# Will this change to a Trainium2 kernel pass its check?

The kernel runs 3 model parts in a row (wavlm, owsm, tinymoe) on the 8 cores of one Trainium2 chip. It is written with Tile and Bass and kept as a source tree under src/, which a build step joins into one file. The check builds it, runs it in the instruction-level simulator with the race detector on, and compares the outputs with a reference. The source before the change passes.

## The change

~~~diff
--- a/src/common/matmul.py
+++ b/src/common/matmul.py
@@ -7,17 +7,18 @@
 def transpose(nc, out, in_, ident):
     return nc.tensor.transpose(out, in_, ident)
 def affine(nc, engine, out, in_, scale=None, bias=None):
+    tensor = nc.gpsimd if engine == "pool" else nc.vector
     if engine == "act":
         if scale is None and bias is None:
             nc.scalar.copy(out, in_)
         else:
             nc.scalar.activation(out, in_, ACT.Identity, bias=0.0 if bias is None else bias, scale=1.0 if scale is None else scale)
     elif scale is None and bias is None:
-        nc.vector.tensor_copy(out, in_)
+        tensor.tensor_copy(out, in_)
     elif bias is None:
-        nc.vector.tensor_scalar(out, in_, scale, None, ALU.mult)
+        tensor.tensor_scalar(out, in_, scale, None, ALU.mult)
     elif scale is None:
-        nc.vector.tensor_scalar(out, in_, bias, None, ALU.add)
+        tensor.tensor_scalar(out, in_, bias, None, ALU.add)
     else:
-        nc.vector.tensor_scalar(out, in_, scale, bias, ALU.mult, ALU.add)
+        tensor.tensor_scalar(out, in_, scale, bias, ALU.mult, ALU.add)
 
--- a/src/common/rowblock.py
+++ b/src/common/rowblock.py
@@ -11,7 +11,7 @@
     for q in range(STEPS):
         for k in range(kt):
             arrived = transpose(nc, ps[k // 2][:, k % 2, q, :], received[:, q, k : kt * 128 : kt], ctx["ident"][:])
-    for k in range(kt):
-        affine(nc, "act" if k % 8 in (1, 4, 6) else "dve", out[:, k, :], ps[k // 2][:, k % 2, :, :].rearrange("p q t -> p (q t)"))
+    for i, pair in enumerate(ps):
+        affine(nc, "act" if i % 2 else "dve", out[:, 2 * i : 2 * i + 2, :], pair[:].rearrange("p k q t -> p k (q t)"))
     return arrived
 
--- a/src/owsm/constants.py
+++ b/src/owsm/constants.py
@@ -48,7 +48,7 @@
 def folded_gains(ctx):
     nc = ctx.nc
     scale_rows(nc, "dve", ctx["o_win"][:], gain(ctx, "g_g")[1])
-    scale_rows(nc, "act", ctx["o_wqkv"][:].rearrange("p i k n -> p k i n"), gain(ctx, "g_a")[1])
+    scale_rows(nc, "pool", ctx["o_wqkv"][:].rearrange("p i k n -> p k i n"), gain(ctx, "g_a")[1])
 def folded_mid_gain(ctx):
     scale_rows(ctx.nc, "dve", ctx["o_wmup"][:], gain(ctx, "g_m")[1])
 
--- a/src/owsm/mlp.py
+++ b/src/owsm/mlp.py
@@ -18,5 +18,5 @@
 def down(ctx):
     md = ctx.new("o_md")
     first = lambda: ctx.exchange.send(ctx["o_md0"][:], md[0:16, 0, :], STACK)
-    rows.partial(ctx, md, ctx["o_mdr"], ctx["o_hid"], ctx["o_wmdown"], ctx.arena.banks(6, 7, 0, 1), first)
+    rows.partial(ctx, md, ctx["o_mdr"], ctx["o_hid"], ctx["o_wmdown"], ctx.arena.banks(4, 5, 0, 1), first)
 
--- a/src/schedule.py
+++ b/src/schedule.py
@@ -43,14 +43,14 @@
     mixout.widen(ctx)
     consts.keep_warm(ctx, 7, 3)
     z, chunks = mixout.project(ctx, z)
-    w_loads.third(ctx, stream, ctx.mix_arrived)
+    w_loads.third(ctx, stream, ctx.spread)
     o_loads.weights(ctx, stream)
     consts.keep_warm(ctx, 7, 7)
     mixout.first_norm(ctx, z, chunks)
     mixout.residual(ctx)
     ffn.up(ctx, 1)
     constants.columns(ctx)
-    rows = ffn.down(ctx, 1, 6)
+    rows = ffn.down(ctx, 1, (6, 7), (2, 3))
     ffn.second_norm(ctx, 1, rows)
 def owsm(ctx, stream):
     ctx.exchange.open(EARLY, 9)
@@ -90,29 +90,30 @@
     x2 = merge.begin(ctx)
     merge.total(ctx, x2)
     norm_mid.run(ctx, x2)
-    ffn.second_norm(ctx, 0, ffn.down(ctx, 0, 4))
-    w_handover.send(ctx, 0)
+    rows = ffn.down(ctx, 0, (4, 5), (6, 7))
     mlp.up(ctx)
     t_loads.cache(ctx, stream, "k", ctx.mid_arrived)
     t_loads.weights(ctx, stream)
     turned = norm.begin(ctx)
     mlp.down(ctx)
+    ffn.second_norm(ctx, 0, rows)
+    w_handover.send(ctx, 0)
     cache.turn(ctx, ctx.arena.banks(3, 4), range(0, 8))
-    return turned
-def tinymoe(ctx, stream, turned):
+    y1 = o_handover.begin(ctx, (6, 7))
+    return turned, y1
+def tinymoe(ctx, stream, turned, y1):
     norm.turned_input(ctx, turned)
     t_loads.cache(ctx, stream, "v", ctx.first_arrived)
     t_loads.out_weight(ctx, stream)
     norm.scaled(ctx)
     ps = qkv.project(ctx)
     factor = norm.rms(ctx)
-    norm.rows(ctx)
+    o_handover.total(ctx, y1)
     qkv.rotate(ctx, ps, factor)
     qkv.spread(ctx)
     t_attention.scores(ctx)
     t_attention.softmax(ctx)
-    y1 = o_handover.begin(ctx, (5, 6))
-    o_handover.total(ctx, y1)
+    norm.rows(ctx)
     w_handover.store(ctx, 0)
     t_attention.mix(ctx)
     output.partial(ctx)
@@ -125,5 +126,5 @@
     with ctx.tc.manual_schedule(engines=ORDERED):
         consts.build(ctx)
         wavlm(ctx, stream)
-        tinymoe(ctx, stream, owsm(ctx, stream))
+        tinymoe(ctx, stream, *owsm(ctx, stream))
 
--- a/src/tinymoe/attention.py
+++ b/src/tinymoe/attention.py
@@ -5,7 +5,7 @@
 def scores(ctx):
     nc, qbd, kt, ident = ctx.nc, ctx["t_qbd"], ctx["t_kt"], ctx["ident"]
     s = ctx.arena.bank(1, (ROWS, CACHE), F32, "s")
-    own = ctx.arena.bank(7, (ROWS, 1), F32, "own")
+    own = ctx.arena.bank(5, (ROWS, 1), F32, "own")
     for n in range(PAIRS):
         q = qbd[:, ROWS * n : ROWS * (n + 1)]
         nc.tensor.matmul(own[:], q, ctx["t_knew"][:, n : n + 1], start=n == 0, stop=n == PAIRS - 1)
--- a/src/tinymoe/norm.py
+++ b/src/tinymoe/norm.py
@@ -32,10 +32,10 @@
     rstd(ctx, factor, factor, EPS, 1.0 / DIM)
     return factor
 def rows(ctx):
-    nc, x2, x, ident = ctx.nc, ctx["o_x2r"], ctx.new("t_x"), ctx["ident"][0:SEQS, 0:SEQS]
+    nc, x2, x, ident = ctx.nc, ctx["o_x2r"], ctx.new("t_x"), ctx["ident"][:, 0:SEQS]
     for n, cols in enumerate(COLS):
         row = ctx.arena.bank(3 + n, (SEQS, 512), F32, "x")
-        pairs = [(ctx["ones"][0:1, 0:SEQS], ctx["o_bmdown"][:, cols])] + [(ident, x2[0:SEQS, i, cols]) for i in range(2)]
+        pairs = [(ctx["ones"][0:1, 0:SEQS], ctx["o_bmdown"][:, cols])] + [(ident, x2[:, i, cols]) for i in range(2)]
         accumulate(nc, row[:], [*pairs, (ctx["fold16"][:], ctx["o_md0"][:, cols])])
         nc.scalar.copy(x[:, cols], row[:])
 
--- a/src/wavlm/ffn.py
+++ b/src/wavlm/ffn.py
@@ -17,20 +17,21 @@
             for k in range(KT):
                 nc.tensor.matmul(ps[:, i, :], ctx["w_wup"][:, k, units], x1t[:, k, g, :], start=False, stop=last and k == KT - 1, skip_group_check=True)
         nc.scalar.activation(hid[:, PER_BANK * b : PER_BANK * (b + 1), :], ps[:], ACT.Gelu_apprx_tanh)
-def down(ctx, g, bank):
+def down(ctx, g, banks, row_banks):
     nc, hid, x1, zt = ctx.nc, ctx[f"w_hid{g}"], ctx["w_x1"], ctx.new(f"w_zt{g}")
-    rows = [ctx.arena.bank(2 + i, (HALF, CHUNK), F32, "z2") for i in range(2)]
+    rows = [ctx.arena.bank(b, (HALF, CHUNK), F32, "z2") for b in row_banks]
     for ps, cols in zip(rows, CHUNKS):
-        accumulate(nc, ps[:], [(ctx["ident"][:, HALF * g : HALF * (g + 1)], x1[:, i, cols]) for i in range(2)], stop=False)
-    ps = ctx.arena.bank(bank, (128, DT, HALF), F32, "zt")
+        pairs = [(ctx["ident"][:, HALF * g : HALF * (g + 1)], x1[:, i, cols]) for i in range(2)]
+        accumulate(nc, ps[:], [*pairs, (ctx["ones"][0:1, 0:HALF], ctx["w_bdown"][:, cols])], stop=False)
+    half = DT // 2
+    turned = [ctx.arena.bank(b, (128, half, HALF), F32, "zt") for b in banks]
     for c in range(HT):
         w = ctx[f"w_wdown{c // 6}"][:, c % 6, :]
         for d in range(DT):
-            nc.tensor.matmul(ps[:, d, :], w[:, 128 * d : 128 * (d + 1)], hid[:, c, :], start=c == 0 and d == 0,
-                             stop=c == HT - 1 and d == DT - 1, skip_group_check=True)
-    half = DT // 2
+            nc.tensor.matmul(turned[d // half][:, d % half, :], w[:, 128 * d : 128 * (d + 1)], hid[:, c, :], start=c == 0 and d % half == 0,
+                             stop=c == HT - 1 and d % half == half - 1, skip_group_check=True)
     for i, engine in enumerate(("dve", "act")):
-        affine(nc, engine, zt[:, half * i : half * (i + 1), :], ps[:, half * i : half * (i + 1), :])
+        affine(nc, engine, zt[:, half * i : half * (i + 1), :], turned[i][:])
     for d in range(DT):
         cols = slice(128 * (d % half), 128 * (d % half + 1))
         nc.tensor.matmul(rows[d // half][:, cols], zt[:, d, :], ctx["ident"][:], start=False, stop=d % half == half - 1)
--- a/src/wavlm/loads.py
+++ b/src/wavlm/loads.py
@@ -2,7 +2,7 @@
 from src.common.toeplitz import relative
 from src.common.vecs import Columns
 from src.wavlm.config import BIAS_WIDTH, BLOCK, HEADS, HT, KT, REL, TT, ZERO
-FREE = ("g_a", "b_a", "b_down", "g_m", "b_m", "b_o")
+FREE = ("g_a", "b_a", "g_m", "b_m", "b_o")
 def by_partition(w, kt=KT):
     return w[:, :].rearrange("(p k) n -> p k n", k=kt)
 def first(ctx, stream):
@@ -14,7 +14,7 @@
     stream.load("w_wq", by_partition(ins["wavlm_w_q"]))
     stream.load("w_wk", by_partition(ins["wavlm_w_k"]))
     stream.flush("qk")
-    ctx.w_cols = Columns(ctx, stream, "w_rows", "w_cols", [(k, ins[f"wavlm_{k}"]) for k in ("b_q", "b_k", "g_a", "b_a")])
+    ctx.w_cols = Columns(ctx, stream, "w_rows", "w_cols", [(k, ins[f"wavlm_{k}"]) for k in ("b_q", "b_k")])
     up_bias = ins["wavlm_b_up"][:].rearrange("(b p r) -> p b r", p=128, r=2)
     stream.load("w_bup", up_bias, lambda t: t[:].rearrange("p (b r) -> p b r", r=2))
     stream.flush("columns")
@@ -33,6 +33,7 @@
     ctx.nc.gpsimd.memset(ctx.new("w_free")[:], 0.0)
     for i, key in enumerate(FREE):
         stream.load("w_free", ins[f"wavlm_{key}"][:].unsqueeze(0), lambda t, i=i: t[0:1, i, :])
+    stream.load("w_bdown", ins["wavlm_b_down"][:].unsqueeze(0))
     stream.flush("out")
     up = ins["wavlm_w_up"][:, :].rearrange("(k p) n -> p k n", p=128)
     for k in range(0, KT, 2):
--- a/src/wavlm/mixout.py
+++ b/src/wavlm/mixout.py
@@ -1,7 +1,6 @@
 from src.common.ctx import ALU, BF16, F32
-from src.common.fold import split
 from src.common.matmul import accumulate, affine, transpose
-from src.common.norm import normalise, normalise_halves, row_stats, rstd
+from src.common.norm import row_stats, rstd
 from src.wavlm.config import CHUNK, EPS, HALF, KT, TT
 def turn_mix(ctx):
     nc, mixr, mixt = ctx.nc, ctx["w_mixr"], ctx.new("w_mixt")
@@ -9,24 +8,24 @@
     for c, ps in enumerate(tiles):
         for j in range(TT):
             ctx.mix_arrived = transpose(nc, ps[:, j, :], mixr[:, j, 96 * c : 96 * (c + 1)], ctx["ident"][:])
-    for c, ps in enumerate(tiles):
+    for c, (engine, ps) in enumerate(zip(("dve", "act"), tiles)):
         src = ps[:].rearrange("p j (g i a) -> p g i a j", g=2, i=4)
         dst = mixt[:, c, :, :].rearrange("p i (g a j) -> p g i a j", g=2, j=TT)
         for g in range(2):
-            affine(nc, "act" if g else "dve", dst[:, g], src[:, g])
+            affine(nc, engine, dst[:, g], src[:, g])
 def widen(ctx):
     nc, wide, free, first = ctx.nc, [ctx.new("w_widea"), ctx.new("w_widem")], ctx["w_free"], ctx["first"]
     banks = ctx.arena.banks(0, 1, 5, 6)
-    for i, rows in enumerate(((0,), (1, 2), (3,), (4,))):
+    for i in range(4):
         for cols in CHUNKS:
             ps = banks.take((128, CHUNK), F32, "wide")
-            accumulate(nc, ps[:], [(first[:], free[:, r, cols]) for r in rows])
+            ctx.spread = nc.tensor.matmul(ps[:], first[:], free[:, i, cols], start=True, stop=True)
             affine(nc, "act" if i % 2 else "dve", wide[i // 2][:, i % 2, cols], ps[:])
 CHUNKS = [slice(CHUNK * i, CHUNK * (i + 1)) for i in range(2)]
 def begin(ctx):
     z = [ctx.arena.bank(2 + i, (128, CHUNK), F32, "z") for i in range(2)]
     for ps, cols in zip(z, CHUNKS):
-        pairs = [(ctx["ident"][:], ctx["w_xown"][:, cols]), (ctx["first"][:], ctx["w_free"][:, 5, cols])]
+        pairs = [(ctx["ident"][:], ctx["w_xown"][:, cols]), (ctx["first"][:], ctx["w_free"][:, 4, cols])]
         accumulate(ctx.nc, ps[:], pairs, stop=False)
     return z
 def project(ctx, z):
@@ -37,25 +36,22 @@
         accumulate(nc, ps[:], pairs, start=False)
     return [ps[:] for ps in z], chunks
 def first_norm(ctx, z, chunks):
-    nc, small = ctx.nc, ctx.new("w_small")
+    nc, small, wide, t, x1 = ctx.nc, ctx.new("w_small"), ctx["w_widea"], ctx.new("w_t"), ctx.new("w_x1")
     stats = row_stats(nc, small, z, slice(0, 128))
     r = small[:, 40:41]
     rstd(ctx, r, stats[:, 1:2], EPS)
-    n, n32 = ctx.new("w_n"), ctx.new("w_n32")
-    normalise_halves(nc, small[:, 42:43], [n[:, c] for c in chunks], z, stats[:, 0:1], r)
-    x1t = ctx.new("w_x1t")
-    ps = ctx.arena.bank(4, (128, KT, 128), BF16, "x1t")
+    for ps, cols in zip(z, chunks):
+        nc.vector.scalar_tensor_tensor(t[:, cols], ps, stats[:, 0:1], wide[:, 0, cols], ALU.subtract, ALU.mult)
+    nc.vector.scalar_tensor_tensor(x1[:, 0, :], t[:], r, wide[:, 1, :], ALU.mult, ALU.add)
+    x1t, half = ctx.new("w_x1t"), KT // 2
+    banks = [ctx.arena.bank(b, (128, half, 128), BF16, "x1t") for b in (4, 6)]
     for k in range(KT):
-        transpose(nc, ps[:, k, :], n[:, 128 * k : 128 * (k + 1)], ctx["ident"][:])
+        transpose(nc, banks[k // half][:, k % half, :], x1[:, 0, 128 * k : 128 * (k + 1)], ctx["ident"][:])
     for g in (1, 0):
-        for k in range(KT):
-            dst, src = x1t[:, k, g, :], ps[:, k, HALF * g : HALF * (g + 1)]
-            affine(nc, "act" if k % 2 else "dve", dst, src, ctx.w_cols.col("g_a", k), ctx.w_cols.col("b_a", k))
-    for ps, cols in zip(z, chunks):
-        normalise(nc, n32[:, cols], ps, stats[:, 0:1], r)
+        for i, (engine, ps) in enumerate(zip(("dve", "act"), banks)):
+            affine(nc, engine, x1t[:, half * i : half * (i + 1), g, :], ps[:, :, HALF * g : HALF * (g + 1)])
 def residual(ctx):
-    nc, x1, n32, wide = ctx.nc, ctx.new("w_x1"), ctx["w_n32"], ctx["w_widea"]
-    nc.vector.tensor_tensor(n32[:], n32[:], wide[:, 0, :], ALU.mult)
-    nc.vector.tensor_tensor(n32[:], n32[:], wide[:, 1, :], ALU.add)
-    split(nc, x1[:, 0, :], x1[:, 1, :], n32[:])
+    nc, t, x1 = ctx.nc, ctx["w_t"], ctx["w_x1"]
+    nc.vector.scalar_tensor_tensor(t[:], t[:], ctx["w_small"][:, 40:41], ctx["w_widea"][:, 1, :], ALU.mult, ALU.add)
+    nc.vector.tensor_tensor(x1[:, 1, :], t[:], x1[:, 0, :], ALU.subtract)
 
--- a/src/wavlm/plan.py
+++ b/src/wavlm/plan.py
@@ -10,8 +10,8 @@
         Buf("w_wk", (128, KT, SLICE), BF16, "w_load", "w_qkv"),
         Buf("w_wv", (128, KT, SLICE), BF16, "w_load", "w_qkv"),
         Buf("w_bv", (128, SLICE), BF16, "w_load", "w_qkv"),
-        Buf("w_rows", (64, 128), BF16, "w_load", "w_qkv"),
-        Buf("w_cols", (128, 64), F32, "w_load", "w_up"),
+        Buf("w_rows", (8, 128), BF16, "w_load", "w_qkv"),
+        Buf("w_cols", (128, 8), F32, "w_load", "w_qkv"),
         Buf("w_bup", (128, HT), BF16, "w_load", "w_qkv"),
         Buf("w_bupt", (HT, 128), BF16, "w_qkv", "w_hand"),
         Buf("w_rel", (128, HEADS, REL), BF16, "w_load", "w_attn"),
@@ -28,13 +28,13 @@
         Buf("w_wo", (96, 8, DIM), BF16, "w_load", "w_out"),
         Buf("w_xown", (128, DIM), BF16, "w_load", "w_out"),
         Buf("w_mixt", (96, 2, 4, 128), BF16, "w_out", "w_out"),
-        Buf("w_n", (128, DIM), BF16, "w_out", "w_out"),
-        Buf("w_n32", (128, DIM), F32, "w_out", "w_up"),
+        Buf("w_t", (128, DIM), F32, "w_out", "w_up"),
         Buf("w_small", (128, 64), F32, "w_out", "w_up"),
-        Buf("w_x1", (128, 2, DIM), BF16, "w_up", "o_mid"),
+        Buf("w_x1", (128, 2, DIM), BF16, "w_out", "o_mid"),
         Buf("w_x1t", (128, KT, 2, HALF), BF16, "w_out", "w_hand"),
-        Buf("w_free", (128, 6, DIM), BF16, "w_load", "w_out"),
-        Buf("w_widea", (128, 2, DIM), F32, "w_out", "w_up"),
+        Buf("w_free", (128, 5, DIM), BF16, "w_load", "w_out"),
+        Buf("w_bdown", (1, DIM), BF16, "w_load", "o_mid"),
+        Buf("w_widea", (128, 2, DIM), BF16, "w_out", "w_up"),
         Buf("w_widem", (128, 2, DIM), BF16, "w_out", "o_mid"),
         Buf("w_wup", (128, KT, HIDDEN), BF16, "w_load", "w_hand"),
         *(Buf(f"w_wdown{i}", (128, 6, DIM), BF16, "w_out", "o_mid") for i in range(4)),
~~~

## Review

The diff reorders calls in src/schedule.py, moves PSUM banks in ffn.down, mlp.down and attention.scores, and changes the handle passed to w_loads.third. This look, from the schedule hunks, asks in what order the steps of owsm and tinymoe are issued and which of them stand between the two halves of the second WavLM feed-forward.

~~~text
$ cat -n src/schedule.py | sed -n '52,130p'
52	    constants.columns(ctx)
53	    rows = ffn.down(ctx, 1, 6)
54	    ffn.second_norm(ctx, 1, rows)
55	def owsm(ctx, stream):
56	    ctx.exchange.open(EARLY, 9)
57	    gate.clear_pads(ctx)
58	    constants.own_rows(ctx)
59	    products = constants.bias_products(ctx)
60	    norm_in.normalise_own(ctx)
61	    ffn.up(ctx, 0)
62	    constants.folded_sums(ctx, *products)
63	    constants.folded_gains(ctx)
64	    t_loads.tables(ctx)
65	    norm_in.turn(ctx)
66	    local_in.gate(ctx)
67	    local_in.product_half(ctx)
68	    o_attention.queries_keys(ctx)
69	    w_handover.send(ctx, 1)
70	    gate.norm_gate(ctx)
71	    o_attention.values(ctx)
72	    work = o_attention.start(ctx)
73	    between = {0: lambda: gate.turn(ctx), 1: lambda: gate.convolve(ctx, 0), 2: lambda: gate.convolve(ctx, 1),
74	               5: lambda: o_attention.send_head(ctx, 0)}
75	    for i in work.steps:
76	        work.step(i)
77	        between.get(i, lambda: None)()
78	    o_attention.send_head(ctx, 1)
79	    ctx.exchange.close()
80	    output.clear(ctx)
81	    ctx.exchange.open(LATE, 14, "late")
82	    constants.folded_mid_gain(ctx)
83	    branch.local_out(ctx)
84	    merge.convolve(ctx, 1)
85	    consts.keep_warm(ctx, 7, 3)
86	    branch.attention_out(ctx)
87	    merge.convolve(ctx, 0)
88	    merge.project(ctx)
89	    w_handover.store(ctx, 1)
90	    x2 = merge.begin(ctx)
91	    merge.total(ctx, x2)
92	    norm_mid.run(ctx, x2)
93	    ffn.second_norm(ctx, 0, ffn.down(ctx, 0, 4))
94	    w_handover.send(ctx, 0)
95	    mlp.up(ctx)
96	    t_loads.cache(ctx, stream, "k", ctx.mid_arrived)
97	    t_loads.weights(ctx, stream)
98	    turned = norm.begin(ctx)
99	    mlp.down(ctx)
100	    cache.turn(ctx, ctx.arena.banks(3, 4), range(0, 8))
101	    return turned
102	def tinymoe(ctx, stream, turned):
103	    norm.turned_input(ctx, turned)
104	    t_loads.cache(ctx, stream, "v", ctx.first_arrived)
105	    t_loads.out_weight(ctx, stream)
106	    norm.scaled(ctx)
107	    ps = qkv.project(ctx)
108	    factor = norm.rms(ctx)
109	    norm.rows(ctx)
110	    qkv.rotate(ctx, ps, factor)
111	    qkv.spread(ctx)
112	    t_attention.scores(ctx)
113	    t_attention.softmax(ctx)
114	    y1 = o_handover.begin(ctx, (5, 6))
115	    o_handover.total(ctx, y1)
116	    w_handover.store(ctx, 0)
117	    t_attention.mix(ctx)
118	    output.partial(ctx)
119	    y2 = output.begin(ctx)
120	    o_handover.store(ctx)
121	    output.finish(ctx, y2)
122	    ctx.exchange.close()
123	def run(ctx):
124	    stream = Stream(ctx)
125	    with ctx.tc.manual_schedule(engines=ORDERED):
126	        consts.build(ctx)
127	        wavlm(ctx, stream)
128	        tinymoe(ctx, stream, owsm(ctx, stream))
~~~

mlp.up, norm.begin and mlp.down would now stand between ffn.down(ctx, 0, (4, 5), (6, 7)) and its second_norm, so the rows in banks 6 and 7 stay live across them. This look, from the mlp.py hunk, asks which banks mlp.up takes, and in what order the tensor engine reaches them.

~~~text
$ cat -n src/owsm/mlp.py | sed -n '1,22p'
1	from src.common import rowblock
2	from src.common.ctx import ACT, F32
3	from src.common.exchange import STACK
4	from src.owsm import rows
5	from src.owsm.config import KT, TOKENS
6	from src.owsm.constants import B_MUP
7	def up(ctx):
8	    nc, h2, hid = ctx.nc, ctx.new("o_h2"), ctx.new("o_hid")
9	    ctx.mid_arrived = rowblock.turn(ctx, h2, ctx["o_n2r"], KT, (0, 1, 2, 3))
10	    banks = [ctx.arena.bank(4 + i, (128, TOKENS), F32, "mup") for i in range(2)]
11	    for k in range(KT):
12	        for i, ps in enumerate(banks):
13	            nc.tensor.matmul(ps[:], ctx["o_wmup"][:, k, 128 * i : 128 * (i + 1)], h2[:, k, :], start=k == 0, stop=k == KT - 1)
14	    for i, ps in enumerate(banks):
15	        bias = ctx["o_bcols"][:, B_MUP + i : B_MUP + i + 1]
16	        nc.scalar.activation(hid[:, i, :], ps[:], ACT.Silu, bias=bias)
17	    nc.scalar.preload_act_table(ACT.Exp)
18	def down(ctx):
19	    md = ctx.new("o_md")
20	    first = lambda: ctx.exchange.send(ctx["o_md0"][:], md[0:16, 0, :], STACK)
21	    rows.partial(ctx, md, ctx["o_mdr"], ctx["o_hid"], ctx["o_wmdown"], ctx.arena.banks(6, 7, 0, 1), first)
~~~

Lines 9 to 10 answer it: mlp.up turns through banks 0 to 3 and holds mup in banks 4 and 5, so 6 and 7 are untouched there. This look, from the rowblock.py hunk and that call, asks the shape of each PSUM tile in rowblock.turn, the type of its elements, and whether a pair always holds two k values for the new merged copies.

~~~text
$ cat -n src/common/rowblock.py | sed -n '1,20p'
1	from src.common.ctx import BF16
2	from src.common.exchange import STACK
3	from src.common.matmul import affine, transpose
4	STEPS = 3
5	def gather(ctx, received, rows):
6	    for q in range(STEPS):
7	        ctx.exchange.send(received[:, q, :], rows(q), STACK)
8	def turn(ctx, out, received, kt, banks):
9	    nc = ctx.nc
10	    ps = [ctx.arena.bank(b, (128, 2, STEPS, 128), BF16, "rows") for b in banks]
11	    for q in range(STEPS):
12	        for k in range(kt):
13	            arrived = transpose(nc, ps[k // 2][:, k % 2, q, :], received[:, q, k : kt * 128 : kt], ctx["ident"][:])
14	    for k in range(kt):
15	        affine(nc, "act" if k % 8 in (1, 4, 6) else "dve", out[:, k, :], ps[k // 2][:, k % 2, :, :].rearrange("p q t -> p (q t)"))
16	    return arrived
~~~

The mlp.py lines show bank numbers passed to arena.bank and arena.banks, but not what happens to a bank still in use. This look, from those calls and the bank hunks, asks for every bank request in src, with its numbers and tile name, so that the new numbers can be set against their neighbours.

~~~text
$ grep -rnE 'arena\.banks?\(|rowblock\.(turn|[a-z]+)\(|banks\.take\(' src
src/tinymoe/norm.py:10:    ps = ctx.arena.bank(2, (128, KT, SEQS), F32, "xt")
src/tinymoe/norm.py:28:    ps = ctx.arena.bank(1, (SEQS, 1), F32, "ss")
src/tinymoe/norm.py:37:        row = ctx.arena.bank(3 + n, (SEQS, 512), F32, "x")
src/tinymoe/output.py:10:        ps = ctx.arena.bank((0, 5, 6)[n], (SEQS, 512), F32, "part")
src/tinymoe/output.py:16:    out = [ctx.arena.bank(1 + n, (SEQS, 512), F32, "y2") for n in range(len(COLS))]
src/tinymoe/attention.py:7:    s = ctx.arena.bank(1, (ROWS, CACHE), F32, "s")
src/tinymoe/attention.py:8:    own = ctx.arena.bank(7, (ROWS, 1), F32, "own")
src/tinymoe/attention.py:34:    ps, pt = ctx.arena.bank(2, (128, KEYS, ROWS), BF16, "pt"), ctx.new("t_pt")
src/tinymoe/attention.py:38:    vx, vps = ctx.new("t_vx"), ctx.arena.bank(3, (ROWS, HEAD), F32, "vx")
src/tinymoe/attention.py:41:    o = ctx.arena.bank(4, (HEAD, ROWS), F32, "o")
src/tinymoe/cache.py:8:        ps = banks.take((128, KEYS, 128), BF16, "kt")
src/tinymoe/qkv.py:5:    ps = ctx.arena.bank(0, (SEQS, QKV), F32, "qkv")
src/tinymoe/qkv.py:24:    ps = ctx.arena.bank(2, (128, GROUP + 1, SEQS), BF16, "qkt")
src/wavlm/project.py:6:    banks = ctx.arena.banks(0, 1, 2, 3)
src/wavlm/project.py:7:    tiles = [banks.take((128, TT, 128), BF16, "xt") for k in range(4)]
src/wavlm/project.py:16:            ps = banks.take((128, TT, 128), BF16, "xt")
src/wavlm/project.py:22:    banks = ctx.arena.banks(4, 5, 6, 7)
src/wavlm/project.py:24:    ps = ctx.arena.bank(6, (HT, 128), BF16, "bup")
src/wavlm/project.py:30:            ps = banks.take((hi - lo, 512), F32, name)
src/wavlm/project.py:40:        ps = banks.take((128, SLICE), F32, "v")
src/wavlm/mixout.py:8:    tiles = [ctx.arena.bank(c, (96, TT, 128), BF16, "mixt") for c in range(2)]
src/wavlm/mixout.py:19:    banks = ctx.arena.banks(0, 1, 5, 6)
src/wavlm/mixout.py:22:            ps = banks.take((128, CHUNK), F32, "wide")
src/wavlm/mixout.py:27:    z = [ctx.arena.bank(2 + i, (128, CHUNK), F32, "z") for i in range(2)]
src/wavlm/mixout.py:47:    ps = ctx.arena.bank(4, (128, KT, 128), BF16, "x1t")
src/wavlm/attention.py:15:    banks = ctx.arena.banks(0, 1, 2), ctx.arena.banks(3, 4), ctx.arena.banks(5, 6)
src/wavlm/ffn.py:11:        ps = ctx.arena.bank(bank, (128, PER_BANK, HALF), F32, "up")
src/wavlm/ffn.py:22:    rows = [ctx.arena.bank(2 + i, (HALF, CHUNK), F32, "z2") for i in range(2)]
src/wavlm/ffn.py:25:    ps = ctx.arena.bank(bank, (128, DT, HALF), F32, "zt")
src/schedule.py:100:    cache.turn(ctx, ctx.arena.banks(3, 4), range(0, 8))
src/common/arena.py:43:        return self.arena.bank(bank, shape, dtype, name)
src/common/vecs.py:19:        ps = self.ctx.arena.bank(bank, (128, n), BF16, "cols")
src/common/consts.py:43:    ps = ctx.arena.bank(bank, (128, 512), F32, "warm")
src/common/rowblock.py:10:    ps = [ctx.arena.bank(b, (128, 2, STEPS, 128), BF16, "rows") for b in banks]
src/common/attend.py:18:        self.s[i] = s = self.s_banks.take((128, self.keys), F32, "s")
src/common/attend.py:25:        ps = self.t_banks.take((128, self.kt, 128), BF16, "pt")
src/common/attend.py:31:        o = self.o_banks.take((128, 65), F32, "o")
src/owsm/handover.py:10:        ps = ctx.arena.bank(b, (OWN, 512), F32, "y1")
src/owsm/norm_in.py:13:    rowblock.gather(ctx, ctx["o_nr"], lambda q: n[1 + q : HALF : TILES, :])
src/owsm/norm_in.py:15:    ctx.rows_arrived = rowblock.turn(ctx, ctx.new("o_h"), ctx["o_nr"], KT, (0, 1, 2, 3))
(63 lines in all)
~~~

Line 10 answers the shape: each pair tile is (128, 2, 3, 128) BF16, and lines 11 to 13 fill both k. The grep printed 40 of its 63 lines, with src/common/arena.py line 43 the wrapper, and left the reuse of a bank unanswered. This look, from that line, asks what arena.bank does when the bank's former tile is still in use, and how Buf lifetimes become offsets.

~~~text
$ cat -n src/common/arena.py | sed -n '1,80p'
1	from dataclasses import dataclass
2	from concourse import bass, mybir
3	SBUF_BYTES = 190 * 1024
4	BANK_BYTES = 2048
5	ALIGN = 64
6	@dataclass(frozen=True)
7	class Buf:
8	    name: str
9	    shape: tuple
10	    dtype: object
11	    first: str
12	    last: str
13	    @property
14	    def bytes(self):
15	        n = mybir.dt.size(self.dtype)
16	        for d in self.shape[1:]:
17	            n *= d
18	        return -(-n // ALIGN) * ALIGN
19	def pack(bufs, stages):
20	    at = {s: i for i, s in enumerate(stages)}
21	    placed, offsets = [], {}
22	    order = sorted(bufs, key=lambda b: (-(at[b.last] - at[b.first] + 1) * b.bytes, b.name))
23	    for b in order:
24	        lo, hi = at[b.first], at[b.last]
25	        assert lo <= hi, b
26	        busy = sorted((o, o + n) for o, n, f, l in placed if f <= hi and lo <= l)
27	        off = 0
28	        for start, end in busy:
29	            if off + b.bytes <= start:
30	                break
31	            off = max(off, end)
32	        placed.append((off, b.bytes, lo, hi))
33	        offsets[b.name] = off
34	    top = max(o + n for o, n, _, _ in placed)
35	    assert top <= SBUF_BYTES, f"the SBUF plan needs {top} bytes"
36	    return offsets
37	class Banks:
38	    def __init__(self, arena, ids):
39	        self.arena, self.ids, self.k = arena, list(ids), 0
40	    def take(self, shape, dtype, name):
41	        bank = self.ids[self.k % len(self.ids)]
42	        self.k += 1
43	        return self.arena.bank(bank, shape, dtype, name)
44	class Arena:
45	    def __init__(self, tc, bufs, stages):
46	        self.bufs = {b.name: b for b in bufs}
47	        assert len(self.bufs) == len(bufs), "two buffers of one name"
48	        self.offsets = pack(bufs, stages)
49	        self.tc, self.count = tc, 0
50	        self.sbuf = tc.sbuf_pool(name="arena", bufs=1)
51	        self.psum = tc.psum_pool(name="banks", bufs=1)
52	    def __enter__(self):
53	        self.sb_pool = self.sbuf.__enter__()
54	        self.ps_pool = self.psum.__enter__()
55	        return self
56	    def __exit__(self, *exc):
57	        self.psum.__exit__(*exc)
58	        self.sbuf.__exit__(*exc)
59	    def tile(self, name):
60	        b = self.bufs[name]
61	        return self.sb_pool.tile(list(b.shape), b.dtype, name=name, offset=self.offsets[name])
62	    def bank(self, bank, shape, dtype, name):
63	        self.count += 1
64	        return self.ps_pool.tile(list(shape), dtype, name=f"{name}_{self.count}", offset=bank * BANK_BYTES)
65	    def banks(self, *ids):
66	        return Banks(self, ids)
~~~

Lines 51 and 62 to 64 answer it: one PSUM pool, each bank request a new tile at offset bank * 2048, with no check in arena itself. Open: rows in 6 and 7 until second_norm, SBUF of second_norm past its stage, norm.rows moved later. This look, from the ffn.py hunk, asks which tiles second_norm reads and makes.

~~~text
$ cat -n src/wavlm/ffn.py | sed -n '1,56p'
1	from src.common.ctx import ACT, ALU, BF16, F32
2	from src.common.matmul import accumulate, affine
3	from src.common.norm import row_stats, rstd
4	from src.wavlm.config import CHUNK, DT, EPS, HALF, HT, KT
5	from src.wavlm.mixout import CHUNKS
6	UP_BANKS = (0, 1, 5)
7	PER_BANK = HT // len(UP_BANKS)
8	def up(ctx, g):
9	    nc, x1t, hid = ctx.nc, ctx["w_x1t"], ctx.new(f"w_hid{g}")
10	    for b, bank in enumerate(UP_BANKS):
11	        ps = ctx.arena.bank(bank, (128, PER_BANK, HALF), F32, "up")
12	        slots = ctx["ident"][0:HT, PER_BANK * b : PER_BANK * (b + 1)].unsqueeze(2).to_broadcast([HT, PER_BANK, HALF])
13	        nc.tensor.matmul(ps[:], ctx["w_bupt"][:], slots, start=True, stop=False, skip_group_check=True)
14	        for i in range(PER_BANK):
15	            c, last = PER_BANK * b + i, i == PER_BANK - 1
16	            units = slice(256 * (c // 2) + c % 2, 256 * (c // 2 + 1), 2)
17	            for k in range(KT):
18	                nc.tensor.matmul(ps[:, i, :], ctx["w_wup"][:, k, units], x1t[:, k, g, :], start=False, stop=last and k == KT - 1, skip_group_check=True)
19	        nc.scalar.activation(hid[:, PER_BANK * b : PER_BANK * (b + 1), :], ps[:], ACT.Gelu_apprx_tanh)
20	def down(ctx, g, bank):
21	    nc, hid, x1, zt = ctx.nc, ctx[f"w_hid{g}"], ctx["w_x1"], ctx.new(f"w_zt{g}")
22	    rows = [ctx.arena.bank(2 + i, (HALF, CHUNK), F32, "z2") for i in range(2)]
23	    for ps, cols in zip(rows, CHUNKS):
24	        accumulate(nc, ps[:], [(ctx["ident"][:, HALF * g : HALF * (g + 1)], x1[:, i, cols]) for i in range(2)], stop=False)
25	    ps = ctx.arena.bank(bank, (128, DT, HALF), F32, "zt")
26	    for c in range(HT):
27	        w = ctx[f"w_wdown{c // 6}"][:, c % 6, :]
28	        for d in range(DT):
29	            nc.tensor.matmul(ps[:, d, :], w[:, 128 * d : 128 * (d + 1)], hid[:, c, :], start=c == 0 and d == 0,
30	                             stop=c == HT - 1 and d == DT - 1, skip_group_check=True)
31	    half = DT // 2
32	    for i, engine in enumerate(("dve", "act")):
33	        affine(nc, engine, zt[:, half * i : half * (i + 1), :], ps[:, half * i : half * (i + 1), :])
34	    for d in range(DT):
35	        cols = slice(128 * (d % half), 128 * (d % half + 1))
36	        nc.tensor.matmul(rows[d // half][:, cols], zt[:, d, :], ctx["ident"][:], start=False, stop=d % half == half - 1)
37	    return rows
38	def second_norm(ctx, g, rows):
39	    nc, z2, small, wide = ctx.nc, ctx.new(f"w_z2{g}"), ctx.new(f"w_small{g}"), ctx["w_widem"]
40	    stats = row_stats(nc, small, [ps[:] for ps in rows], slice(0, HALF))
41	    r, y = small[:, 40:41], ctx.new(f"w_y{g}")
42	    rstd(ctx, r, stats[:, 1:2], EPS)
43	    for ps, cols in zip(rows, CHUNKS):
44	        nc.vector.scalar_tensor_tensor(z2[:, cols], ps[:], stats[:, 0:1], wide[0:HALF, 0, cols], ALU.subtract, ALU.mult)
45	    nc.vector.scalar_tensor_tensor(y[:], z2[:], r, wide[0:HALF, 1, :], ALU.mult, ALU.add)
~~~

Lines 39 to 45 answer it: second_norm(ctx, 0, rows) makes w_z20, w_small0 and w_y0 and reads w_widem, last stage o_mid in the plan hunk, and it would run after mlp.up, norm.begin and mlp.down. This look, from those names, asks the order of the stages and which late buffers of WavLM and OWSM begin or end in which stage.

~~~text
$ grep -rnE 'STAGES|stages = |"o_mid", "t_|"w_hand", "o_mid"|Buf\(f?"[wo]_[^)]*\).*"(o_mid|w_hand|o_down|o_mlp|t_[a-z]+)"\)' src
src/main.py:15:    with Arena(tc, schedule.bufs(), schedule.STAGES) as ctx.arena:
src/wavlm/plan.py:4:HALVES = ((1, "w_up", "w_up"), (0, "w_hand", "o_mid"))
src/wavlm/plan.py:16:        Buf("w_bupt", (HT, 128), BF16, "w_qkv", "w_hand"),
src/wavlm/plan.py:34:        Buf("w_x1", (128, 2, DIM), BF16, "w_up", "o_mid"),
src/wavlm/plan.py:35:        Buf("w_x1t", (128, KT, 2, HALF), BF16, "w_out", "w_hand"),
src/wavlm/plan.py:38:        Buf("w_widem", (128, 2, DIM), BF16, "w_out", "o_mid"),
src/wavlm/plan.py:39:        Buf("w_wup", (128, KT, HIDDEN), BF16, "w_load", "w_hand"),
src/wavlm/plan.py:40:        *(Buf(f"w_wdown{i}", (128, 6, DIM), BF16, "w_out", "o_mid") for i in range(4)),
src/wavlm/plan.py:45:        Buf("w_y0", (HALF, DIM), BF16, "o_mid", "t_norm"),
src/schedule.py:19:STAGES = (
src/owsm/plan.py:15:        Buf("o_rows", (16, 128), BF16, "w_load", "w_hand"),
src/owsm/plan.py:17:        Buf("o_gains", (128, 6, KT), BF16, "w_load", "o_mid"),
src/owsm/plan.py:18:        Buf("o_gains32", (128, 6, KT), F32, "w_up", "o_mid"),
src/owsm/plan.py:28:        Buf("o_bgate", (1, HALF), BF16, "w_load", "w_hand"),
src/owsm/plan.py:30:        Buf("o_bmdown", (1, DIM), BF16, "w_load", "t_out"),
src/owsm/plan.py:32:        Buf("o_small", (128, 128), F32, "w_hand", "o_mid"),
src/owsm/plan.py:33:        Buf("o_n", (64, DIM), BF16, "w_hand", "w_hand"),
src/owsm/plan.py:55:        Buf("o_mg", (128, TT, DIM), BF16, "o_merge", "o_mid"),
src/owsm/plan.py:56:        Buf("o_mgr", (128, TT, DIM), BF16, "o_branch", "o_mid"),
src/owsm/plan.py:57:        Buf("o_x2", (OWN, 2, DIM), BF16, "o_mid", "t_out"),
src/owsm/plan.py:60:        Buf("o_x2r", (128, 2, DIM), BF16, "o_branch", "t_out"),
src/owsm/plan.py:63:        Buf("o_md", (128, TT, DIM), BF16, "o_mdown", "t_out"),
src/owsm/plan.py:64:        Buf("o_mdr", (128, TT, DIM), BF16, "o_branch", "t_out"),
src/owsm/plan.py:65:        Buf("o_md0", (128, DIM), BF16, "o_branch", "t_out"),
src/owsm/plan.py:66:        Buf("o_y1", (OWN, DIM), BF16, "t_norm", "t_out"),
~~~

The grep answers in part: w_widem ends in o_mid, HALVES holds (0, w_hand, o_mid), and o_md begins in o_mdown, a name printed only there; STAGES stands at line 19 of src/schedule.py. This look, from that line, asks the order of the stages, the engines in ORDERED, and what precedes mixout.widen, w_loads.third and ffn.down(ctx, 1).

~~~text
$ cat -n src/schedule.py | sed -n '1,54p'
1	from concourse import mybir
2	from src.common import consts
3	from src.common.ctx import ACT
4	from src.common.stream import Stream
5	from src.owsm import attention as o_attention
6	from src.owsm import branch, constants, gate, local_in, merge, mlp, norm_in, norm_mid
7	from src.owsm import handover as o_handover
8	from src.owsm import loads as o_loads
9	from src.owsm import plan as o_plan
10	from src.tinymoe import attention as t_attention
11	from src.tinymoe import cache, norm, output, qkv
12	from src.tinymoe import loads as t_loads
13	from src.tinymoe import plan as t_plan
14	from src.wavlm import attention as w_attention
15	from src.wavlm import ffn, mixout, project
16	from src.wavlm import handover as w_handover
17	from src.wavlm import loads as w_loads
18	from src.wavlm import plan as w_plan
19	STAGES = (
20	    "w_load w_qkv w_attn w_out w_up w_hand o_local o_qkv o_attn o_branch o_merge o_mid o_mup o_mdown"
21	    " t_norm t_qkv t_attn t_out"
22	).split()
23	ORDERED = {mybir.EngineType.PE, mybir.EngineType.DVE, mybir.EngineType.Activation, mybir.EngineType.Pool}
24	EARLY, LATE = "w_all1 o_nr o_gsr o_mixr o_aur".split(), "o_mgr o_n2r o_x2r o_md0 o_mdr w_all0 o_all t_partr".split()
25	def bufs():
26	    return [*consts.bufs("w_load", "t_out"), *w_plan.bufs(), *o_plan.bufs(), *t_plan.bufs()]
27	def wavlm(ctx, stream):
28	    w_handover.declare(ctx)
29	    o_handover.declare(ctx)
30	    ctx.exchange.open(["w_mixr"], 1)
31	    w_loads.first(ctx, stream)
32	    w_loads.second(ctx, stream)
33	    o_loads.vectors(ctx, stream)
34	    t_loads.vectors(ctx, stream)
35	    consts.keep_warm(ctx, 7, 12)
36	    project.turn_x(ctx)
37	    project.qkv(ctx)
38	    w_attention.attend(ctx)
39	    w_attention.scatter_mix(ctx)
40	    ctx.exchange.close()
41	    ctx.nc.scalar.preload_act_table(ACT.Gelu_apprx_tanh)
42	    z = mixout.begin(ctx)
43	    mixout.widen(ctx)
44	    consts.keep_warm(ctx, 7, 3)
45	    z, chunks = mixout.project(ctx, z)
46	    w_loads.third(ctx, stream, ctx.mix_arrived)
47	    o_loads.weights(ctx, stream)
48	    consts.keep_warm(ctx, 7, 7)
49	    mixout.first_norm(ctx, z, chunks)
50	    mixout.residual(ctx)
51	    ffn.up(ctx, 1)
52	    constants.columns(ctx)
53	    rows = ffn.down(ctx, 1, 6)
54	    ffn.second_norm(ctx, 1, rows)
~~~

Lines 19 to 24 answer it: o_mid, o_mup, o_mdown, t_norm run in that order; by lines 42 and 43 mixout.begin precedes widen. Open: a tile begun after o_mid over w_widem, which the delayed second_norm still reads, and o_x2r read on all 128 partitions. This look, from those stages and the norm.py hunk, asks which buffers begin from o_mid to t_norm and who writes o_x2r.

~~~text
$ grep -rnE '"(o_mid|o_mup|o_mdown|t_norm)", "[a-z_]+"\)|o_x2r|"pool"|def scale_rows|HALVES|^(DIM|SEQS|OWN|TT|KT|HALF|CACHE|KEYS|PAIRS|QKV)\b.* = ' src
src/tinymoe/norm.py:9:    nc, x2, b, ident, ones = ctx.nc, ctx["o_x2r"], ctx["o_bmdown"], ctx["ident"][0:SEQS, 0:SEQS], ctx["ones"][0:1, 0:SEQS]
src/tinymoe/norm.py:35:    nc, x2, x, ident = ctx.nc, ctx["o_x2r"], ctx.new("t_x"), ctx["ident"][0:SEQS, 0:SEQS]
src/tinymoe/config.py:1:SEQS, CACHE, HEAD, GROUP = 16, 512, 64, 3
src/tinymoe/config.py:2:DIM, PREV = 1536, 1024
src/tinymoe/config.py:4:KT = KT_A + KT_B
src/tinymoe/config.py:5:KEYS = CACHE // 128
src/tinymoe/config.py:6:PAIRS = SEQS // 2
src/tinymoe/config.py:8:QKV = (GROUP + 2) * HEAD
src/tinymoe/plan.py:7:        *(Buf(f"t_w{k}", (128, KT, n * HEAD), BF16, "o_mup", "t_qkv") for k, n in (("q", GROUP), ("k", 1), ("v", 1))),
src/tinymoe/plan.py:8:        Buf("t_k", (128, SEQS, KEYS, HEAD), BF16, "o_mup", "o_mdown"),
src/tinymoe/plan.py:9:        Buf("t_v", (128, SEQS, KEYS, HEAD), BF16, "t_norm", "t_attn"),
src/tinymoe/plan.py:10:        Buf("t_wo", (HEAD, GROUP, DIM), BF16, "t_norm", "t_out"),
src/tinymoe/plan.py:11:        Buf("t_kt", (128, PAIRS, CACHE), BF16, "o_mdown", "t_attn"),
src/tinymoe/plan.py:18:        Buf("t_xt", (128, KT, SEQS), BF16, "t_norm", "t_norm"),
src/tinymoe/plan.py:19:        Buf("t_sq", (128, KT, SEQS), F32, "t_norm", "t_norm"),
src/tinymoe/plan.py:20:        Buf("t_sum", (128, SEQS + 8), F32, "t_norm", "t_qkv"),
src/tinymoe/plan.py:21:        Buf("t_ht", (128, KT, SEQS), BF16, "t_norm", "t_qkv"),
src/tinymoe/plan.py:22:        Buf("t_x", (SEQS, PREV), BF16, "t_norm", "t_out"),
src/wavlm/config.py:4:KT = DIM // 128
src/wavlm/config.py:5:TT = BLOCK // 128
src/wavlm/config.py:13:HALF = 64
src/wavlm/plan.py:4:HALVES = ((1, "w_up", "w_up"), (0, "w_hand", "o_mid"))
src/wavlm/plan.py:41:        *(Buf(f"w_hid{g}", (128, HT, HALF), BF16, first, last) for g, first, last in HALVES),
src/wavlm/plan.py:42:        *(Buf(f"w_zt{g}", (128, DT, HALF), BF16, first, last) for g, first, last in HALVES),
src/wavlm/plan.py:43:        *(Buf(f"w_z2{g}", (HALF, DIM), F32, first, last) for g, first, last in HALVES),
src/wavlm/plan.py:44:        *(Buf(f"w_small{g}", (HALF, 64), F32, first, last) for g, first, last in HALVES),
src/wavlm/plan.py:45:        Buf("w_y0", (HALF, DIM), BF16, "o_mid", "t_norm"),
src/schedule.py:24:EARLY, LATE = "w_all1 o_nr o_gsr o_mixr o_aur".split(), "o_mgr o_n2r o_x2r o_md0 o_mdr w_all0 o_all t_partr".split()
src/common/fold.py:3:def scale_rows(nc, engine, w, gain):
src/owsm/config.py:3:OWN = TOKENS // 8
src/owsm/config.py:4:KT = DIM // 128
src/owsm/config.py:5:TT = TOKENS // 128
src/owsm/config.py:9:HALF = 256
src/owsm/plan.py:57:        Buf("o_x2", (OWN, 2, DIM), BF16, "o_mid", "t_out"),
src/owsm/plan.py:58:        Buf("o_n2", (OWN, DIM), BF16, "o_mid", "o_mup"),
src/owsm/plan.py:60:        Buf("o_x2r", (128, 2, DIM), BF16, "o_branch", "t_out"),
src/owsm/plan.py:61:        Buf("o_h2", (128, KT, TOKENS), BF16, "o_mup", "o_mup"),
src/owsm/plan.py:62:        Buf("o_hid", (128, 2, TOKENS), BF16, "o_mup", "o_mdown"),
src/owsm/plan.py:63:        Buf("o_md", (128, TT, DIM), BF16, "o_mdown", "t_out"),
src/owsm/plan.py:66:        Buf("o_y1", (OWN, DIM), BF16, "t_norm", "t_out"),
(41 lines in all)
~~~

The grep shows t_k, t_w, o_h2 and o_hid beginning in o_mup, o_md and t_kt in o_mdown, all after w_widem, w_z20 and w_small0 end; its last line was cut, so the writer of o_x2r is not shown. This look, from src/wavlm/plan.py line 43, asks the sizes and stages that place the three buffers.

~~~text
$ cat -n src/wavlm/plan.py | sed -n '1,50p'
1	from src.common.arena import Buf
2	from src.common.ctx import BF16, F32
3	from src.wavlm.config import BLOCK, DIM, DT, HALF, HEAD, HEADS, HIDDEN, HT, KT, REL, SLICE, TT
4	HALVES = ((1, "w_up", "w_up"), (0, "w_hand", "o_mid"))
5	def bufs():
6	    return [
7	        *(Buf(f"w_in{i}", (128, TT // 2, DIM), BF16, "w_load", "w_load") for i in range(2)),
8	        Buf("w_xt", (128, KT, BLOCK), BF16, "w_load", "w_qkv"),
9	        Buf("w_wq", (128, KT, SLICE), BF16, "w_load", "w_qkv"),
10	        Buf("w_wk", (128, KT, SLICE), BF16, "w_load", "w_qkv"),
11	        Buf("w_wv", (128, KT, SLICE), BF16, "w_load", "w_qkv"),
12	        Buf("w_bv", (128, SLICE), BF16, "w_load", "w_qkv"),
13	        Buf("w_rows", (64, 128), BF16, "w_load", "w_qkv"),
14	        Buf("w_cols", (128, 64), F32, "w_load", "w_up"),
15	        Buf("w_bup", (128, HT), BF16, "w_load", "w_qkv"),
16	        Buf("w_bupt", (HT, 128), BF16, "w_qkv", "w_hand"),
17	        Buf("w_rel", (128, HEADS, REL), BF16, "w_load", "w_attn"),
18	        Buf("w_q01", (128, BLOCK), BF16, "w_qkv", "w_attn"),
19	        Buf("w_k01", (128, BLOCK), BF16, "w_qkv", "w_attn"),
20	        Buf("w_q2", (64, BLOCK), BF16, "w_qkv", "w_attn"),
21	        Buf("w_k2", (64, BLOCK), BF16, "w_qkv", "w_attn"),
22	        Buf("w_v", (128, TT, HEADS, HEAD + 1), BF16, "w_qkv", "w_attn"),
23	        *(Buf(f"w_p{i}", (128, BLOCK), BF16, "w_attn", "w_attn") for i in range(3)),
24	        *(Buf(f"w_pt{i}", (128, TT, 128), BF16, "w_attn", "w_attn") for i in range(3)),
25	        Buf("w_soft", (128, 64), F32, "w_attn", "w_attn"),
26	        Buf("w_mix", (128, TT, SLICE), BF16, "w_attn", "w_attn"),
27	        Buf("w_mixr", (128, TT, SLICE), BF16, "w_load", "w_out"),
28	        Buf("w_wo", (96, 8, DIM), BF16, "w_load", "w_out"),
29	        Buf("w_xown", (128, DIM), BF16, "w_load", "w_out"),
30	        Buf("w_mixt", (96, 2, 4, 128), BF16, "w_out", "w_out"),
31	        Buf("w_n", (128, DIM), BF16, "w_out", "w_out"),
32	        Buf("w_n32", (128, DIM), F32, "w_out", "w_up"),
33	        Buf("w_small", (128, 64), F32, "w_out", "w_up"),
34	        Buf("w_x1", (128, 2, DIM), BF16, "w_up", "o_mid"),
35	        Buf("w_x1t", (128, KT, 2, HALF), BF16, "w_out", "w_hand"),
36	        Buf("w_free", (128, 6, DIM), BF16, "w_load", "w_out"),
37	        Buf("w_widea", (128, 2, DIM), F32, "w_out", "w_up"),
38	        Buf("w_widem", (128, 2, DIM), BF16, "w_out", "o_mid"),
39	        Buf("w_wup", (128, KT, HIDDEN), BF16, "w_load", "w_hand"),
40	        *(Buf(f"w_wdown{i}", (128, 6, DIM), BF16, "w_out", "o_mid") for i in range(4)),
41	        *(Buf(f"w_hid{g}", (128, HT, HALF), BF16, first, last) for g, first, last in HALVES),
42	        *(Buf(f"w_zt{g}", (128, DT, HALF), BF16, first, last) for g, first, last in HALVES),
43	        *(Buf(f"w_z2{g}", (HALF, DIM), F32, first, last) for g, first, last in HALVES),
44	        *(Buf(f"w_small{g}", (HALF, 64), F32, first, last) for g, first, last in HALVES),
45	        Buf("w_y0", (HALF, DIM), BF16, "o_mid", "t_norm"),
46	        Buf("w_y1", (HALF, DIM), BF16, "w_up", "o_merge"),
47	    ]
~~~

Lines 38 to 44 give w_widem (128, 2, DIM) BF16 from w_out to o_mid and, from w_hand to o_mid, w_z20 (HALF, DIM) F32 and w_small0 (HALF, 64) F32; each ends before o_mup. pack places by span times bytes, so the OWSM buffers count too. This look, from the plan lines printed earlier, asks their shapes and stages.

~~~text
$ cat -n src/owsm/plan.py | sed -n '1,72p'
1	from src.common.arena import Buf
2	from src.common.ctx import BF16, F32
3	from src.owsm.config import DIM, HALF, HEAD, HEADS, KT, MERGE_TAPS, OWN, PAD, TAPS, TOKENS, TT
4	def bufs():
5	    load = "w_out"
6	    return [
7	        Buf("o_win", (128, KT, 2 * HALF), BF16, load, "o_local"),
8	        Buf("o_wqkv", (128, 3, KT, 128), BF16, load, "o_qkv"),
9	        Buf("o_wo", (128, 8, 128), BF16, load, "o_branch"),
10	        Buf("o_wout", (128, 8, 2, 128), BF16, load, "o_branch"),
11	        Buf("o_wmerge", (128, 2, DIM), BF16, load, "o_merge"),
12	        Buf("o_wmup", (128, KT, 256), BF16, load, "o_mup"),
13	        Buf("o_wmdown", (128, 2, DIM), BF16, load, "o_mdown"),
14	        Buf("o_rel", (128, HEADS, 640), BF16, load, "o_attn"),
15	        Buf("o_rows", (16, 128), BF16, "w_load", "w_hand"),
16	        Buf("o_cols", (128, 16), F32, "w_load", "o_mup"),
17	        Buf("o_gains", (128, 6, KT), BF16, "w_load", "o_mid"),
18	        Buf("o_gains32", (128, 6, KT), F32, "w_up", "o_mid"),
19	        Buf("o_chan", (128, 3, 2), BF16, "w_load", "w_up"),
20	        Buf("o_chan32", (128, 3, 2), F32, "w_up", "o_attn"),
21	        Buf("o_bcols", (128, 7), F32, "w_hand", "o_mup"),
22	        Buf("o_brow", (1, 2, HALF), BF16, "w_hand", "o_local"),
23	        Buf("o_taps", (TAPS, HALF), BF16, "w_load", "w_up"),
24	        Buf("o_mtaps", (2 * MERGE_TAPS, 128), BF16, "w_load", "w_up"),
25	        Buf("o_tapcols", (128, 2 * TAPS + 2 * MERGE_TAPS), F32, "w_up", "w_up"),
26	        Buf("o_diag", (128, 2, TAPS, 128), BF16, "w_up", "o_attn"),
27	        Buf("o_mdiag", (128, 2, MERGE_TAPS, 128), BF16, "w_up", "o_merge"),
28	        Buf("o_bgate", (1, HALF), BF16, "w_load", "w_hand"),
29	        Buf("o_bmerge", (1, DIM), BF16, "w_load", "o_merge"),
30	        Buf("o_bmdown", (1, DIM), BF16, "w_load", "t_out"),
31	        Buf("o_own", (64, OWN), BF16, "w_hand", "o_merge"),
32	        Buf("o_small", (128, 128), F32, "w_hand", "o_mid"),
33	        Buf("o_n", (64, DIM), BF16, "w_hand", "w_hand"),
34	        Buf("o_nr", (128, TT, DIM), BF16, "w_hand", "o_local"),
35	        Buf("o_h", (128, KT, TOKENS), BF16, "o_local", "o_qkv"),
36	        Buf("o_at", (128, 2, TOKENS), BF16, "o_local", "o_attn"),
37	        Buf("o_gate", (128, TT, HALF), F32, "o_local", "o_attn"),
38	        Buf("o_gs", (128, 6 * TT), F32, "o_local", "o_qkv"),
39	        Buf("o_gsr", (128, 8, 6 * TT), F32, "w_hand", "o_attn"),
40	        Buf("o_qt", (128, TOKENS), BF16, "o_qkv", "o_attn"),
41	        Buf("o_kt", (128, TOKENS), BF16, "o_qkv", "o_attn"),
42	        Buf("o_v", (128, TT, HEADS, HEAD + 1), BF16, "o_qkv", "o_attn"),
43	        *(Buf(f"o_p{i}", (128, TOKENS), BF16, "o_attn", "o_attn") for i in range(3)),
44	        *(Buf(f"o_pt{i}", (128, TT, 128), BF16, "o_attn", "o_attn") for i in range(3)),
45	        Buf("o_soft", (128, 32), F32, "o_attn", "o_attn"),
46	        Buf("o_mix", (128, TT, 128), BF16, "o_attn", "o_attn"),
47	        Buf("o_mixt", (128, TOKENS), BF16, "o_attn", "o_branch"),
48	        Buf("o_mixr", (128, 8, TOKENS), BF16, "w_hand", "o_branch"),
49	        Buf("o_gn", (128, TT, HALF), BF16, "o_attn", "o_attn"),
50	        Buf("o_ut", (128, 2, TOKENS + 2 * PAD), BF16, "w_hand", "o_attn"),
51	        Buf("o_au", (128, 2, TOKENS), BF16, "o_attn", "o_branch"),
52	        Buf("o_aur", (128, 2, 8, TOKENS), BF16, "w_hand", "o_branch"),
53	        Buf("o_pair", (128, 2, TOKENS + 2), BF16, "w_hand", "o_merge"),
54	        Buf("o_put", (128, 2, TOKENS), BF16, "o_merge", "o_merge"),
55	        Buf("o_mg", (128, TT, DIM), BF16, "o_merge", "o_mid"),
56	        Buf("o_mgr", (128, TT, DIM), BF16, "o_branch", "o_mid"),
57	        Buf("o_x2", (OWN, 2, DIM), BF16, "o_mid", "t_out"),
58	        Buf("o_n2", (OWN, DIM), BF16, "o_mid", "o_mup"),
59	        Buf("o_n2r", (128, TT, DIM), BF16, "o_branch", "o_mup"),
60	        Buf("o_x2r", (128, 2, DIM), BF16, "o_branch", "t_out"),
61	        Buf("o_h2", (128, KT, TOKENS), BF16, "o_mup", "o_mup"),
62	        Buf("o_hid", (128, 2, TOKENS), BF16, "o_mup", "o_mdown"),
63	        Buf("o_md", (128, TT, DIM), BF16, "o_mdown", "t_out"),
64	        Buf("o_mdr", (128, TT, DIM), BF16, "o_branch", "t_out"),
65	        Buf("o_md0", (128, DIM), BF16, "o_branch", "t_out"),
66	        Buf("o_y1", (OWN, DIM), BF16, "t_norm", "t_out"),
67	    ]
~~~

The plan gives the OWSM sizes and stages: o_md, o_h2 and o_hid begin after o_mid, so offsets decide whether w_widem or w_z20 shares bytes with them or with t_k. Still open are the remaining buffers, the rows of w_rows cut to 8, and the writer of o_x2r. This look, from those names, asks for all three.

~~~text
$ grep -rnE 'Buf\(f?"([^wo]|o[^_]|w[^_])|self\.n\b|[^_]rows\[[^d]|\bn = |send\(ctx\["o_x2r' src
src/tinymoe/plan.py:7:        *(Buf(f"t_w{k}", (128, KT, n * HEAD), BF16, "o_mup", "t_qkv") for k, n in (("q", GROUP), ("k", 1), ("v", 1))),
src/tinymoe/plan.py:8:        Buf("t_k", (128, SEQS, KEYS, HEAD), BF16, "o_mup", "o_mdown"),
src/tinymoe/plan.py:9:        Buf("t_v", (128, SEQS, KEYS, HEAD), BF16, "t_norm", "t_attn"),
src/tinymoe/plan.py:10:        Buf("t_wo", (HEAD, GROUP, DIM), BF16, "t_norm", "t_out"),
src/tinymoe/plan.py:11:        Buf("t_kt", (128, PAIRS, CACHE), BF16, "o_mdown", "t_attn"),
src/tinymoe/plan.py:12:        Buf("t_g", (128, KT), BF16, load, "w_hand"),
src/tinymoe/plan.py:13:        Buf("t_g32", (128, KT), F32, load, "t_norm"),
src/tinymoe/plan.py:14:        Buf("t_angle", (SEQS, 2, HEAD // 2), BF16, load, "w_hand"),
src/tinymoe/plan.py:15:        Buf("t_cos", (SEQS, GROUP + 1, HEAD), F32, load, "t_qkv"),
src/tinymoe/plan.py:16:        Buf("t_sin", (SEQS, GROUP + 1, HEAD), F32, load, "t_qkv"),
src/tinymoe/plan.py:17:        Buf("t_repeat", (SEQS, ROWS), BF16, load, "t_attn"),
src/tinymoe/plan.py:18:        Buf("t_xt", (128, KT, SEQS), BF16, "t_norm", "t_norm"),
src/tinymoe/plan.py:19:        Buf("t_sq", (128, KT, SEQS), F32, "t_norm", "t_norm"),
src/tinymoe/plan.py:20:        Buf("t_sum", (128, SEQS + 8), F32, "t_norm", "t_qkv"),
src/tinymoe/plan.py:21:        Buf("t_ht", (128, KT, SEQS), BF16, "t_norm", "t_qkv"),
src/tinymoe/plan.py:22:        Buf("t_x", (SEQS, PREV), BF16, "t_norm", "t_out"),
src/tinymoe/plan.py:23:        Buf("t_rot", (SEQS, 3, (GROUP + 1) * HEAD), F32, "t_qkv", "t_qkv"),
src/tinymoe/plan.py:24:        Buf("t_qk", (SEQS, GROUP + 1, HEAD), BF16, "t_qkv", "t_qkv"),
src/tinymoe/plan.py:25:        Buf("t_vnew", (SEQS, HEAD), BF16, "t_qkv", "t_attn"),
src/tinymoe/plan.py:26:        Buf("t_vx", (ROWS, HEAD), BF16, "t_attn", "t_attn"),
src/tinymoe/plan.py:27:        Buf("t_qbd", (128, 440), BF16, load, "t_attn"),
src/tinymoe/plan.py:28:        Buf("t_knew", (128, PAIRS), BF16, "t_qkv", "t_attn"),
src/tinymoe/plan.py:29:        Buf("t_soft", (ROWS, 16), F32, "t_attn", "t_attn"),
src/tinymoe/plan.py:30:        Buf("t_p", (ROWS, CACHE), BF16, "t_attn", "t_attn"),
src/tinymoe/plan.py:31:        Buf("t_pt", (128, KEYS, ROWS), BF16, "t_attn", "t_attn"),
src/tinymoe/plan.py:32:        Buf("t_pdiag", (ROWS, ROWS), BF16, "t_attn", "t_attn"),
src/tinymoe/plan.py:33:        Buf("t_mixt", (HEAD, GROUP, SEQS), BF16, "t_attn", "t_out"),
src/tinymoe/plan.py:34:        Buf("t_part", (SEQS, DIM), BF16, "t_out", "t_out"),
src/tinymoe/plan.py:35:        Buf("t_partr", (128, DIM), BF16, "o_branch", "t_out"),
src/tinymoe/plan.py:36:        Buf("t_y2", (SEQS, DIM), BF16, "t_out", "t_out"),
src/tinymoe/loads.py:26:    n = HEAD // 2
src/tinymoe/qkv.py:8:        n = w.shape[-1]
src/tinymoe/qkv.py:14:    nc, rot, qk, n = ctx.nc, ctx.new("t_rot"), ctx.new("t_qk"), HEAD // 2
src/common/norm.py:7:        n = c.shape[-1]
src/common/arena.py:15:        n = mybir.dt.size(self.dtype)
src/common/vecs.py:5:        self.ctx, self.at, n = ctx, {}, 0
src/common/vecs.py:7:        ctx.nc.gpsimd.memset(self.rows[:], 0.0)
src/common/vecs.py:16:        self.n = n
src/common/vecs.py:18:        nc, n = self.ctx.nc, self.n
src/common/vecs.py:20:        transpose(nc, ps[:], self.rows[0:n, :], self.ctx["ident"][0:n, 0:n])
(54 lines in all)
~~~

The grep answers in part: the TinyMoE buffers are listed and src/common/vecs.py line 20 transposes rows 0 to n of w_rows, but the value of n, the writer of o_x2r and the common constants were not shown. Does any delayed reader lose its tile, or does the changed kernel pass?

## Verdict

1. The change delays second_norm(0) past mlp.up, norm.begin and mlp.down, moves banks, delays norm.rows and shortens WavLM tiles. 2. PSUM: second_norm reads its rows (ffn.py 40, 44) from banks 6 and 7. mlp.up takes 0 to 3 and 4, 5 (mlp.py 9-10), norm.begin likely takes bank 2 (norm.py 10), mlp.down now takes 4, 5, 0, 1. Old rows in 2 and 3 would have collided with the turn; the new ones do not. y1 takes 6 and 7 afterwards; project uses bank 0, rms likely 1. 3. SBUF, the risk that weighs most: w_widem, w_z20 and w_small0 end in o_mid but are used in o_mdown. By arena.py 22-33, w_wup takes 0 to 36864 through w_hand (6*3072*2, sizes likely) and four w_wdown follow through o_mid. All three overlap these in stage, so they lie above them. Buffers begun in o_mup and o_mdown (t_k, t_w, o_h2, o_hid, o_md, t_kt) fit below, in those freed bytes; ffn.down precedes the loads. No sharing is likely. 4. norm.rows: o_x2r, o_bmdown and o_md0 last to t_out. Full partitions likely arrive from eight cores; the writer was not read: open, low. 5. Open, low: exchange order of w_all0, n in vecs.py, scale_rows on pool, total SBUF, handle ctx.spread. None is seen to fire.

Forecast: passes.

## The check

~~~text
tile_stack_wavlm_owsm_tinymoe.py: 46 modules, 1532 lines
Relative error of output 0 in the simulator: 3.132e-03
Relative error of output 1 in the simulator: 5.435e-03
Relative error of output 2 in the simulator: 6.024e-03
1 passed
~~~

## What the pass rests on

The run answers the question: the changed kernel passes, with the largest relative error 6.024e-03. Its safety seems to rest most on the rows lying in banks 6 and 7 while mlp.up turns through 0 to 3. This look, from the psum_pool in src/common/arena.py line 51, asks how Tile releases a tile whose bytes a later tile requests while it still has a later reader.

~~~text
$ grep -rnE 'tile slot|releas|overlap' lib/concourse/tile.py
(library or docs, not printed)
~~~

Those lines of tile.py name releases of pools and of shared buffers; how a single tile is released they did not show. This run asks what happens when the rows of the second feed-forward go back to banks 2 and 3 while second_norm stays late.

The rows of ffn.down(ctx, 0) stay live until second_norm after mlp.down; banks 6 and 7 keep them clear of the turn in mlp.up, which takes banks 0 to 3. In banks 2 and 3, the turn's tiles would need the rows released, while their last reader, second_norm on the vector engine, stands behind the turn's copies on that engine. The new tile would wait for second_norm and second_norm for the copies ahead of it, so Tile's scheduler should likely refuse the cycle as a deadlock.

~~~diff
--- a/src/schedule.py
+++ b/src/schedule.py
@@ -90,7 +90,7 @@
     x2 = merge.begin(ctx)
     merge.total(ctx, x2)
     norm_mid.run(ctx, x2)
-    rows = ffn.down(ctx, 0, (4, 5), (6, 7))
+    rows = ffn.down(ctx, 0, (4, 5), (2, 3))
     mlp.up(ctx)
     t_loads.cache(ctx, stream, "k", ctx.mid_arrived)
     t_loads.weights(ctx, stream)
~~~

A deadlock at the build: Tile's scheduler reports a core waiting for a tile slot, likely for a rows tile of mlp.up in bank 2 or 3, and the simulator never starts.

~~~text
tile_stack_wavlm_owsm_tinymoe.py: 46 modules, 1532 lines
E   concourse.bass_interp.DeadlockException: Deadlock detected!
E   Tile t_v_3447 (needed by I-4974, InstRemoteWaitInc from src/common/stream.py:19) is waiting for a slot of tag 'offset=36864 bytes=8192 bufs=1 align_bytes=32' of pool 'arena' (bufs=1); all of that tag's slots are held by t_k_2669.
E   Tile rows_141_2618 (needed by I-2624, InstMatmult from src/common/matmul.py:8) is waiting for a slot of tag 'offset=4096 bytes=2048 bufs=1 align_bytes=32' of pool 'banks' (bufs=1); all of that tag's slots are held by z2_135_2452.
E   If the tiles on a line above must be live at the same time, raise bufs= for their tag or give some of them another tag.
E   If tiles on the same bytes must be live at the same time, give one of them other bytes, for example with offset= or a larger ring window.
Core 0 deadlocked waiting for tile slot t_v_3447 (space=SB, bytes=1048576, tag=Some("offset=36864 bytes=8192 bufs=1 align_bytes=32_arena_97")) in I-4974
Core 0 deadlocked waiting for tile slot rows_141_2618 (space=PSUM, bytes=262144, tag=Some("offset=4096 bytes=2048 bufs=1 align_bytes=32_banks_100")) in I-2624
(cores stuck: [0]; every core's waits and its program are in check.log)
1 failed
~~~

## Why

In the changed src/schedule.py, second_norm(ctx, 0, rows) comes after mlp.up and mlp.down, so the z2 tiles of ffn.down stay live across them. They lie in banks 6 and 7, clear of mlp.up (0 to 5) and mlp.down (4, 5, 0, 1). With only these moved to banks 2 and 3, Tile's scheduler ended the build in a deadlock: a rows tile of the turn in bank 2 (offset 4096) waited for the slot of z2_135_2452, whose reader second_norm stands behind that rows tile's copy on the vector engine. The runs do not isolate the SBUF placement or the reordered exchange. In these versions, z2 tiles in banks 2 and 3 held with second_norm before mlp.up and failed with it after mlp.down, where z2 tiles in 6 and 7 held.

Read before the verdict: src/schedule.py:52-130, src/owsm/mlp.py:1-22, src/common/rowblock.py:1-20, src/common/arena.py:1-80, src/wavlm/ffn.py:1-56, src/schedule.py:1-54, src/wavlm/plan.py:1-50, src/owsm/plan.py:1-72.
